# Will this change to a Trainium2 kernel pass its check?

The kernel runs 3 model parts in a row (t5enc, olmod, granited) on the 8 cores of one Trainium2 chip. It is written with Tile and Bass and kept as a source tree under src/, which a build step joins into one file. The check builds it, runs it in the instruction-level simulator with the race detector on, and compares the outputs with a reference. The source before the change passes.

## The change

~~~diff
--- a/src/schedule.py
+++ b/src/schedule.py
@@ -22,9 +22,9 @@
     F01 X2 F02 F03 X3 F04 O4 O5 X4 X5
 """
 FEED_FORWARD = """
-    sent load_down olmod.allocate olmod.load_qkv olmod.load_keys:12 olmod.rows
-    L1 G:0,2 C:2,3 G:2,4 C:4,5 G:4,5 olmod.load_values:1 L2 L3 G:5,7 J0 D0 part:0,0 sent L4 L5 G:7,9 first_rows sent
-    part:0,1 J1 olmod.masks G:9,11 olmod.keys:0 J2 G:11,13 olmod.load_values:5 olmod.keys:1 J3 I0 olmod.x
+    sent olmod.allocate olmod.load_qkv olmod.load_keys:12 olmod.rows
+    L1 G:0,2 C:2,3 G:2,4 C:4,5 G:4,5 olmod.load_values:1 J0 D0 part:0,0 sent L2 L3 G:5,8 first_rows sent
+    part:0,1 L4 L5 J1 olmod.masks G:8,11 olmod.keys:0 J2 G:11,13 olmod.load_values:5 olmod.keys:1 J3 I0 olmod.x
     olmod.turn_x olmod.keys:2 olmod.rotation olmod.queries olmod.keys:3 olmod.squares sent olmod.gain olmod.keys:4
     J4 olmod.keys:5 olmod.new_values olmod.load_values:10 olmod.no_tokens olmod.place_values J5 olmod.keys:6
     olmod.rotate olmod.tables olmod.keys:7,8 olmod.norm_qk olmod.keys:9 olmod.place_qk olmod.keys:10,11
--- a/src/t5enc/loads.py
+++ b/src/t5enc/loads.py
@@ -27,13 +27,10 @@
         L.w_o, ins["w_o"][:, :].rearrange("(r p j) n -> p r j n", p=P, j=2),
         L.w_o[:].rearrange("p (r j) n -> p r j n", j=2),
     )
-    s.run("t5_ffn", [
-        w_o,
-        *(hidden(L, n, m, name) for n in range(len(SLICES)) for m, name in enumerate(("w_gate", "w_up"))),
-    ])
-def down(L):
-    w = by_tile(L.ins["w_down"])
-    L.stream.run("t5_down", [Load(L.w_d, w[:, j, :], L.w_d[:, j, :], hold=1, lanes=5, piece=2048) for j in range(NF)])
+    w_d = by_tile(ins["w_down"])
+    down = [Load(L.w_d, w_d[:, j, :], L.w_d[:, j, :], piece=1024) for j in range(NF)]
+    first, second, last = ([hidden(L, n, m, name) for m, name in enumerate(("w_gate", "w_up"))] for n in range(3))
+    s.run("t5_ffn", [w_o, *first, *second, *down, *last])
 def hidden(L, n, m, name):
     lo, hi = SLICES[n]
     return Load(L.w_gu[n], by_tile(L.ins[name])[:, :, span(lo, hi - lo)], L.w_gu[n][:, m])
--- a/src/t5enc/steps.py
+++ b/src/t5enc/steps.py
@@ -98,7 +98,6 @@
     return {
         "F": lambda ij: up(*divmod(ij, 10)),
         "C": columns,
-        "load_down": lambda: loads.down(L),
         "sent": lambda: L.stream.payload_sent(),
         "L": lambda i: stats.ffn_row(L, i),
         "G": lambda n, m: ffn.ffn_unit(L, ORDER[n:m]),
~~~

## Review

The diff removes the function down from src/t5enc/loads.py and moves the w_down loads into the t5_ffn run between the second and the last gate and up slices, without hold and lanes and with piece 1024. What do Load, hold, lanes and the stream's run look like around that hunk?

~~~text
$ cat -n src/t5enc/loads.py | sed -n '1,60p'
1	from concourse import bass
2	from src.common.base import P
3	from src.common.layout import by_block, by_tile, span
4	from src.common.stream import Load
5	from src.t5enc.config import DC, HALF, HEADS, NB, NF, NT, SLICES, STRIP
6	def x_tile(L, i):
7	    return Load(L.x[i], L.ins["x"][i * P : (i + 1) * P, :])
8	def w_halves(L, name, which):
9	    src = by_block(L.ins[name][:, :], HALF)
10	    w = L.w_qkv[which]
11	    return [Load(w, src[h], w[:, span(h, 1, HALF), :]) for h in range(2)]
12	def first(L):
13	    s, (low, high) = L.stream, w_halves(L, "w_k", 1)
14	    gains = L.ins["g_a"][:].rearrange("(h p j) -> p h j", p=P, j=HALF)
15	    s.vectors("t5_gain", [(L.g_a, L.g_a[:].rearrange("p (h j) -> p h j", j=HALF), gains)])
16	    s.run("t5_x01", [x_tile(L, 0), x_tile(L, 1)])
17	    s.plain(low)
18	    s.run("t5_x2", [x_tile(L, 2)])
19	    s.plain(high)
20	def rest(L):
21	    s, ins = L.stream, L.ins
22	    s.run("t5_x35", [*(x_tile(L, i) for i in range(3, NT)), *w_halves(L, "w_q", 0), *w_halves(L, "w_v", 2)])
23	    strips = [Load(L.bias[h], bass.AP(ins["pos_bias"], h * NB, [[1, P], [1, STRIP]])) for h in range(HEADS)]
24	    with L.nc.allow_non_contiguous_dma(reason="256 gains, 2 per partition"):
25	        s.run("t5_bias", [*strips, Load(L.g_m, ins["g_m"][:].rearrange("(m p) -> p m", p=P))])
26	    w_o = Load(
27	        L.w_o, ins["w_o"][:, :].rearrange("(r p j) n -> p r j n", p=P, j=2),
28	        L.w_o[:].rearrange("p (r j) n -> p r j n", j=2),
29	    )
30	    s.run("t5_ffn", [
31	        w_o,
32	        *(hidden(L, n, m, name) for n in range(len(SLICES)) for m, name in enumerate(("w_gate", "w_up"))),
33	    ])
34	def down(L):
35	    w = by_tile(L.ins["w_down"])
36	    L.stream.run("t5_down", [Load(L.w_d, w[:, j, :], L.w_d[:, j, :], hold=1, lanes=5, piece=2048) for j in range(NF)])
37	def hidden(L, n, m, name):
38	    lo, hi = SLICES[n]
39	    return Load(L.w_gu[n], by_tile(L.ins[name])[:, :, span(lo, hi - lo)], L.w_gu[n][:, m])
40	def residual(L):
41	    x = L.ins["x"][:, :].rearrange("(i p) n -> p i n", p=P)
42	    L.stream.own(L.xs[:], x[:, :, bass.ds(L.kit.rank * DC, DC)])
~~~

These lines show that Load takes hold, lanes and piece and that w_d was loaded in a run of its own, t5_down; they do not show how run treats the three fields. Every use of w_d, SLICES, t5_down, t5_ffn, load_down and rest in src/ is asked next: where is w_d placed, and who reads it?

~~~text
$ grep -rnE 'w_d\b|w_down|SLICES|t5_down|t5_ffn|load_down|loads\.(rest|down|first)|w_gu' src
src/olmod/down.py:3:from src.common.exchange import SLICES
src/olmod/down.py:36:    L.ex.scatter("z", L.z_all[:], L.z_mine[:], SLICES)
src/olmod/config.py:41:    "w_down": (EVERY, None),
src/olmod/steps.py:59:        "load_down": lambda n: loads.down(L, n),
src/olmod/loads.py:45:    pairs, tail = by_block(L.ins["w_down"], 2), by_tile(L.ins["w_down"])
src/schedule.py:25:    sent load_down olmod.allocate olmod.load_qkv olmod.load_keys:12 olmod.rows
src/schedule.py:35:    load_gate_up:16 mix t5enc.part:1 t5enc.G:13,17 granited.allocate output t5enc.G:17,21 load_down:6 norm_y t5enc.G:21,22
src/common/exchange.py:9:SLICES = "R p (S f) -> S p R f"
src/granited/config.py:25:    "w_down": (None, None, EVERY),
src/granited/loads.py:9:        n: L.ins[n][l].rearrange("(r q t) n -> q r (t n)", r=8, t=4 if n == "w_down" else 2)
src/granited/loads.py:10:        for n in ("w_k", "w_v", "w_q", "w_gate", "w_up", "w_down")
src/granited/loads.py:31:        parts = [(slice(i, i + 1), rows["w_down"][:, 2 * n + i : 2 * n + i + 1]) for i in range(2)]
src/t5enc/down.py:3:from src.common.exchange import SLICES
src/t5enc/down.py:13:            hid, w = L.hid[i % N_HID][:, span(j, 1)], L.w_d[:, j, span(q, 1, WIDE)]
src/t5enc/down.py:20:    L.ex.scatter(("part", i, half), part_view(L, i)[rows], src, SLICES)
src/t5enc/config.py:18:SLICES = ((0, 2), (2, 4), (4, 5))
src/t5enc/config.py:30:    "w_down": (EVERY, None),
src/t5enc/plan.py:5:    DC, DH, HEADS, KT_D, N_HID, N_PB, N_PT, N_SN, N_XY, NEXT, NF, NT, SLICES, SSQ_GROUPS, STRIP, T, D,
src/t5enc/plan.py:34:    L.w_gu = [weights(f"w_gu{lo}", [2, KT_D, (hi - lo) * P]) for lo, hi in SLICES]
src/t5enc/plan.py:35:    L.w_d = down("w_d", [NF, D])
src/t5enc/plan.py:90:    return L.w_gu[n][:, half, k, (j - SLICES[n][0]) * P : (j + 1 - SLICES[n][0]) * P]
src/t5enc/steps.py:13:    loads.first(L)
src/t5enc/steps.py:23:    loads.rest(L)
src/t5enc/steps.py:101:        "load_down": lambda: loads.down(L),
src/t5enc/ffn.py:38:        pe=[*(L.w_gu[n] for n in sorted(slices)), *(L.xy[i] for i in sorted(tiles))],
src/t5enc/loads.py:5:from src.t5enc.config import DC, HALF, HEADS, NB, NF, NT, SLICES, STRIP
src/t5enc/loads.py:30:    s.run("t5_ffn", [
src/t5enc/loads.py:32:        *(hidden(L, n, m, name) for n in range(len(SLICES)) for m, name in enumerate(("w_gate", "w_up"))),
src/t5enc/loads.py:35:    w = by_tile(L.ins["w_down"])
src/t5enc/loads.py:36:    L.stream.run("t5_down", [Load(L.w_d, w[:, j, :], L.w_d[:, j, :], hold=1, lanes=5, piece=2048) for j in range(NF)])
src/t5enc/loads.py:38:    lo, hi = SLICES[n]
src/t5enc/loads.py:39:    return Load(L.w_gu[n], by_tile(L.ins[name])[:, :, span(lo, hi - lo)], L.w_gu[n][:, m])
~~~

src/t5enc/loads.py line 4 imports Load from src/common/stream, and the diff drops hold=1 and lanes=5 from the w_d loads. How does the stream order a run's pieces, what does it wait for before it overwrites a slot, and what does payload_sent do?

~~~text
$ cat -n src/common/stream.py | sed -n '1,80p'
1	from contextlib import nullcontext
2	from typing import Any, NamedTuple
3	class Load(NamedTuple):
4	    tile: Any
5	    src: Any
6	    part: Any = None
7	    piece: int | None = None
8	    hold: int = 0
9	    lanes: int = 0
10	class Stream:
11	    LANES = 10
12	    def __init__(self, tc):
13	        self.tc, self.nc = tc, tc.nc
14	        self.ring = [tc.alloc_semaphore(f"lane{n}") for n in range(self.LANES)]
15	        self.lanes, self.lane = self.LANES, -1
16	        self.payloads = tc.alloc_semaphore("payloads")
17	        self.log = []
18	    def run(self, name, loads):
19	        count, done, moves = [0] * self.LANES, {}, []
20	        for load in loads:
21	            self.lanes = load.lanes or self.lanes
22	            lane = self.lane = (self.lane + 1) % self.lanes
23	            moves.append((load, self.ring[lane], count[lane]))
24	            count[lane] += 16
25	            done.setdefault((self.ring[lane], count[lane]), []).append(load.tile)
26	        with self.tc.tile_critical(name=name, done=done) as section:
27	            for load, sem, before in moves:
28	                self._start(load, sem, before)
29	        self.log.append(section.name)
30	    def _start(self, load, sem, before):
31	        sp = self.nc.sync
32	        if load.hold:
33	            sp.wait_ge(self.payloads, load.hold)
34	        if before:
35	            sp.wait_ge(sem, before)
36	        out = load.tile[:] if load.part is None else load.part
37	        kw = {} if load.piece is None else {"max_dma_last_dim": load.piece}
38	        sp.dma_start(out=out, in_=load.src, **kw).then_inc(sem, 16)
39	    def plain(self, *loads):
40	        for load in loads:
41	            kw = {} if load.piece is None else {"max_dma_last_dim": load.piece}
42	            self.log.append(self.nc.sync.dma_start(out=load.part, in_=load.src, **kw).ins.name)
43	    def payload_sent(self):
44	        self.nc.gpsimd.nop().then_inc(self.payloads, 1)
45	    def vectors(self, name, moves, scattered=None):
46	        nc, sem = self.nc, self.tc.alloc_semaphore(name)
47	        tiles = list({id(t): t for t, _, _ in moves}.values())
48	        short = nc.allow_non_contiguous_dma(reason=scattered) if scattered else nullcontext()
49	        with short, self.tc.tile_critical(name=name, done={(sem, 16 * len(moves)): tiles}) as section:
50	            for _, part, src in moves:
51	                nc.scalar.dma_start(out=part, in_=src).then_inc(sem, 16)
52	        self.log.append(section.name)
53	    def own(self, out, src):
54	        self.log.append(self.nc.gpsimd.dma_start(out=out, in_=src).ins.name)
~~~

The grep places w_d at src/t5enc/plan.py line 35 through down and shows src/t5enc/down.py line 13 as a reader of it; src/common/stream.py lines 21 and 33 show that lanes stays set for later loads and hold waits on payloads. Where does plan.py place w_d, and which tiles share those bytes?

~~~text
$ cat -n src/t5enc/plan.py | sed -n '1,80p'
1	from src.common.arena import cut
2	from src.common.base import BF16, F32, KIB, N_CORES, P
3	from src.common.exchange import Block
4	from src.t5enc.config import (
5	    DC, DH, HEADS, KT_D, N_HID, N_PB, N_PT, N_SN, N_XY, NEXT, NF, NT, SLICES, SSQ_GROUPS, STRIP, T, D,
6	)
7	MIX_O = 0
8	PART_O = 0
9	SEND_O = 8 * KIB
10	XYRAW_O = 16 * KIB
11	SUM_O = 19 * KIB
12	ROWS_O = 20 * KIB
13	SST_O = ROWS_O + NT * DC * 2
14	LAND = 24 * KIB
15	SN_O = 0
16	PB_O = SN_O + N_SN * T * 4
17	PT_O = PB_O + N_PB * T * 2
18	JUNK_O = PT_O
19	SCRATCH = PT_O + N_PT * T * 2
20	def allocate(L):
21	    a = L.arena
22	    L.all_rows = L.nc.dram_tensor("t5_rows", [T, D], BF16)[:, :]
23	    e, f = a.zone("e"), a.zone("f")
24	    L.land, L.scratch = e("land", [LAND // 2]), f("scratch", [SCRATCH // 2])
25	    L.at_k = e.next
26	    w_k, w_q, w_v = (e(name, [KT_D, DC]) for name in ("w_k", "w_q", "w_v"))
27	    L.w_qkv = [w_q, w_k, w_v]
28	    L.xt, L.xyraw = cut(L.land, 0, [KT_D, T]), cut(L.land, XYRAW_O, [2, T])
29	    L.junk = cut(L.scratch, JUNK_O, [D])
30	    x, xy = a.zone("b"), a.zone("b")
31	    L.x = [x(f"x{i}", [D]) for i in range(NT)]
32	    L.xy = [xy(f"xy{i}", [16 * P]) for i in range(NT)]
33	    weights, down = a.zone("d"), a.zone("c")
34	    L.w_gu = [weights(f"w_gu{lo}", [2, KT_D, (hi - lo) * P]) for lo, hi in SLICES]
35	    L.w_d = down("w_d", [NF, D])
36	    attention(L, a.zone("a"))
37	    strips, ffn = a.zone("g"), a.zone("g")
38	    L.bias = [strips(f"bias{h}", [STRIP]) for h in range(HEADS)]
39	    feed_forward(L, ffn, a.zone("h"))
40	def attention(L, z):
41	    L.w_o = z("w_o", [KT_D, DC])
42	    L.qt, L.kt = z("qt", [2, T]), z("kt", [2, T])
43	    L.rb = z("rb", [T], F32)
44	    L.xs, L.xres = z("xs", [NT, DC]), z("xres", [2, T])
45	    L.mixq = [z(f"mixq{n}", [DC]) for n in range(2)]
46	    L.mixt = [z(f"mixt{n}", [2 * P]) for n in range(2)]
47	    L.xyp = [z(f"xyp{n}", [2 * P]) for n in range(N_XY)]
48	    L.sq = [z(f"sq{n}", [2 * P]) for n in range(N_XY)]
49	    L.ssqcol = [z(f"ssqcol{n}", [32]) for n in range(2)]
50	    L.ssqrow = [z(f"ssqrow{n}", [32 * len(group)]) for n, group in enumerate(SSQ_GROUPS)]
51	    L.v = z("v", [NT, HEADS, DH + 1])
52	    L.flip = z("flip", [P])
53	    L.g_a, L.g_af, L.g_m = z("g_a", [KT_D]), z("g_af", [KT_D], F32), z("g_m", [2])
54	    L.ssx, L.rstd, L.split = z("ssx", [NT], F32), z("rstd", [NT], F32), z("split", [NT, 2])
55	    L.nmax = z("nmax", [2 * 2 * NT], F32)
56	    L.rinv = z("rinv", [NT, HEADS], F32)
57	    z.next = z.hi - 32
58	    L.mhalf = z("mhalf", [1], F32)
59	def feed_forward(L, z, sums):
60	    L.hid = [z(f"hid{n}", [NF * P]) for n in range(N_HID)]
61	    L.gu = [z(f"gu{n}", [2 * P]) for n in range(3)]
62	    L.gl = [z(f"gl{n}", [P]) for n in range(3)]
63	    L.rb2 = [z(f"rb2_{n}", [P], F32) for n in range(N_HID)]
64	    L.sst = cut(L.land, SST_O, [2, 8, 32])
65	    L.sum, L.mine0 = cut(L.land, SUM_O, [DC], F32), cut(L.land, SST_O, [DC])
66	    L.ssq = [sums(f"ssq_in{n}", [8 * 32 * len(group)]) for n, group in enumerate(SSQ_GROUPS)]
67	    L.ssq2, L.rstd2, L.split2 = sums("ssq2", [NT, 8], F32), sums("rstd2", [NT], F32), sums("split2", [NT, 2])
68	def attention_banks(L):
69	    a = L.arena
70	    L.pt_bank, (L.o_bank,), L.s = a.fixed("t5enc exps"), a.fixed("t5enc products"), a.fixed("t5enc scores", 1024)
71	    L.ring = a.banks("t5enc attention")
72	def block(L):
73	    L.mix01 = L.arena.tile("mix01", [P, 2 * 8 * 2 * P], BF16, L.at_k)
74	    free = [L.land[:, LAND // 2 - 16 :], L.mix01[:]]
75	    return Block([*free, *(t[:] for t in (*L.xy, *L.ssq))], 2 * NT + len(SSQ_GROUPS) + 4)
76	def next_landing(L, n):
77	    return cut(L.ssq[0], 0, [n], F32)[0:N_CORES]
78	def late_landings(L):
79	    return [L.land[:, XYRAW_O // 2 : XYRAW_O // 2 + 16], L.all_rows]
80	def mix_view(L, i):
~~~

The printed lines of the grep give w_gu slices from SLICES at src/t5enc/config.py line 18 and the loads.rest caller at src/t5enc/steps.py line 23. The schedule reorders L, G, J and D against one another. At which step does steps.py call loads.rest?

~~~text
$ cat -n src/t5enc/steps.py | sed -n '1,80p'
1	from src.common.base import ACTF
2	from src.common.constants import reversal
3	from src.common.layout import span
4	from src.common.matmul import idle
5	from src.common.section import Counters
6	from src.t5enc import attn, down, ffn, loads, plan, qkv, stats, wo
7	from src.t5enc.config import DH, KT_D, NF, ORDER
8	def open_layer(L):
9	    nc = L.nc
10	    plan.allocate(L)
11	    L.ffn_counters = Counters(L.tc, "ffn", "pe", "dve", "act", "mul")
12	    L.ring = L.arena.banks("t5enc start")
13	    loads.first(L)
14	    L.const.first()
15	    nc.scalar.activation(out=L.junk[:, 0:1], in_=L.const.zeros[:, 0:1], func=ACTF.Exp)
16	    idle(nc, L.ring.bank(), L.const.zeros, 8)
17	    nc.gpsimd.memset(L.mhalf[:], -0.5)
18	    L.kit.rank = nc.gpsimd.partition_id()
19	    for col in L.ssqcol:
20	        nc.vector.memset(col[:], 0.0)
21	    nc.vector.memset(L.v[:, :, :, DH : DH + 1], 1.0)
22	    nc.vector.tensor_copy(L.g_af[:], L.g_a[:])
23	    loads.rest(L)
24	def late_constants(L):
25	    for ssq in L.ssq:
26	        L.nc.gpsimd.memset(ssq[:], 0.0)
27	    reversal(L.nc, L.flip[:])
28	    L.const.rest()
29	    loads.residual(L)
30	def start_steps(L):
31	    evacs, first = [], []
32	    def project_k(i):
33	        if i == 0:
34	            first.extend(L.ring.bank() for _ in range(2))
35	            qkv.first_k(L, first, 0, KT_D // 2)
36	        elif i == 1:
37	            qkv.first_k(L, first, KT_D // 2, KT_D)
38	            evacs.extend(lambda n=n, bank=bank: qkv.scale_qk(L, 1, n, bank) for n, bank in enumerate(first))
39	        else:
40	            evacs.append(qkv.project_qk(L, 1, i))
41	    return {
42	        "B": lambda n: idle(L.nc, L.ring.bank(), L.const.zeros, n),
43	        "T": lambda i: qkv.transpose_x(L, i),
44	        "U": lambda i: qkv.row_stats(L, i),
45	        "R": lambda i: stats.row_broadcast(L, L.split[:, i, :], L.rb[:, span(i, 1)]),
46	        "K": project_k,
47	        "E": lambda i: evacs.pop(0)(),
48	        "Q": lambda i: qkv.project_qk(L, 0, i)(),
49	        "V": lambda b: qkv.project_v(L, b)(),
50	    }
51	def attention_steps(L):
52	    def unit(u):
53	        attn.scores(L, u)
54	        attn.softmax(L, u)
55	    def transposes(u):
56	        attn.transpose_p(L, u, 0)
57	        attn.transpose_p(L, u, 1)
58	    def arrive_mix(i, hold=False):
59	        L.ex.arrive(("mix", i), [plan.mix_view(L, i)], hold)
60	    def mix(i):
61	        attn.transpose_mix(L, i)
62	        L.ex.send(("mix", i), plan.mix_view(L, i), L.mixt[i % 2][:])
63	        if i != 1:
64	            arrive_mix(i)
65	    return {
66	        "S": unit,
67	        "P": transposes,
68	        "A": lambda u: attn.attend(L, u),
69	        "N": lambda i: attn.normalize(L, i),
70	        "M": mix,
71	        "H": lambda i: arrive_mix(i, hold=True),
72	        "Y": lambda i: wo.residual_t(L, i),
73	        "V": lambda b: qkv.project_v(L, b)(),
74	        "Q": lambda i: qkv.project_qk(L, 0, i)(),
75	        "O": lambda i: wo.project_o(L, i),
76	        "X": lambda i: wo.send_xy(L, i),
77	    }
78	def feed_forward_steps(L):
79	    later = [lambda: None]
80	    def up(i, j):
~~~

The grep shows src/t5enc/ffn.py line 38 listing w_gu slices and xy tiles together under pe, and the diff moves the G units against the L rows. Which x rows and weight slices does each G unit need, and how are the units claimed and released?

~~~text
$ cat -n src/t5enc/ffn.py | sed -n '1,75p'
1	from src.common.base import ACTF, P
2	from src.common.evacuate import times
3	from src.common.matmul import accumulate
4	from src.t5enc.config import KT_D, N_HID, NF
5	from src.t5enc.plan import weights_of, xy_view
6	N_BANKS = 3
7	def gate_and_up(L, i, j, bank):
8	    xy = xy_view(L, i)
9	    for half in range(2):
10	        pairs = [(weights_of(L, half, k, j), xy[:, k // 2, k % 2 * P : (k % 2 + 1) * P]) for k in range(KT_D)]
11	        last = accumulate(L.nc, bank[:, half * P : (half + 1) * P], pairs)
12	    return last
13	def scale(L, gu, bank, rb2):
14	    return times(
15	        L.nc,
16	        gu[:].rearrange("p (h t) -> p h t", h=2),
17	        bank[:, 0 : 2 * P].rearrange("p (h t) -> p h t", h=2),
18	        rb2[:].unsqueeze(1).broadcast_to([P, 2, P]),
19	    )
20	def gelu(L, g, gu):
21	    return L.nc.scalar.activation(out=g[:], in_=gu[:, 0:P], func=ACTF.Gelu_apprx_tanh)
22	def multiply(L, i, j, g, gu):
23	    return times(L.nc, L.hid[i % N_HID][:, j * P : (j + 1) * P], g[:], gu[:, P : 2 * P])
24	def ffn_up(L, i, j):
25	    bank = L.ring.bank()
26	    gate_and_up(L, i, j, bank)
27	    n = NF * i + j
28	    gu, g = L.gu[n % 3], L.gl[n % 3]
29	    def activate():
30	        scale(L, gu, bank, L.rb2[i % N_HID])
31	        gelu(L, g, gu)
32	    return activate, lambda: multiply(L, i, j, g, gu)
33	def ffn_unit(L, todo):
34	    nc, n, c = L.nc, len(todo), L.ffn_counters
35	    banks = [L.ring.bank() for _ in range(min(n, N_BANKS, len(L.ring.places)))]
36	    tiles, slices = {i for i, j in todo}, {j // 2 for i, j in todo}
37	    done = dict(
38	        pe=[*(L.w_gu[n] for n in sorted(slices)), *(L.xy[i] for i in sorted(tiles))],
39	        dve=[*banks, *(L.rb2[i % N_HID] for i in sorted(tiles))],
40	        act=[],
41	        mul=[*L.gu[:n], *L.gl[:n], *(L.hid[i % N_HID] for i in sorted(tiles))],
42	    )
43	    with c.section(**{name: {n: whole} for name, whole in done.items()}):
44	        for k, (i, j) in enumerate(todo):
45	            if k >= len(banks):
46	                c.wait(nc.tensor, "dve", k - len(banks) + 1)
47	            c.step(gate_and_up(L, i, j, banks[k % len(banks)]), "pe")
48	        for k in range(n + 1):
49	            if k < n:
50	                gu = L.gu[k % 3]
51	                if k >= 3:
52	                    c.wait(nc.vector, "mul", k - 2)
53	                c.wait(nc.vector, "pe", k + 1)
54	                c.step(scale(L, gu, banks[k % len(banks)], L.rb2[todo[k][0] % N_HID]), "dve")
55	                c.wait(nc.scalar, "dve", k + 1)
56	                c.step(gelu(L, L.gl[k % 3], gu), "act")
57	            if k > 0:
58	                c.wait(nc.vector, "act", k)
59	                m = k - 1
60	                c.step(multiply(L, *todo[m], L.gl[m % 3], L.gu[m % 3]), "mul")
~~~

plan.py line 35 puts w_d in zone c, and ffn.py lines 36 to 41 show that a unit holds rb2 and hid by row modulo N_HID. Open hazards are an rb2 row read before its L step, another tile in zone c, and payload counts. What do SLICES, ORDER and N_HID on src/t5enc/config.py give for G:5,8 and G:8,11?

~~~text
$ cat -n src/t5enc/config.py | sed -n '1,55p'
1	from src.common.base import EVERY, N_CORES, P
2	T, D, FF = 768, 2048, 5120
3	NT = T // P
4	HEADS, DH = 4, 64
5	DC = D // N_CORES
6	FC = FF // N_CORES
7	KT_D = D // P
8	HALF = KT_D // 2
9	NF = FC // P
10	RMS_EPS = 1e-6
11	NB = 2 * T - 1
12	STRIP = T + (NT - 1) * P
13	N_SN, N_PB, N_PT = 2, 4, 8
14	N_XY = 3
15	N_HID = 5
16	NEXT = 48
17	DVE_ONLY = (1,)
18	SLICES = ((0, 2), (2, 4), (4, 5))
19	ORDER = [(1, j) for j in range(NF)] + [(i, j) for j in range(NF) for i in range(2, NT)]
20	SSQ_GROUPS = ((0,), (1,), (2, 3), (4, 5))
21	SPEC = {
22	    "w_q": (None, EVERY),
23	    "w_k": (None, EVERY),
24	    "w_v": (None, EVERY),
25	    "pos_bias": (EVERY, None),
26	    "w_o": (None, EVERY),
27	    "g_m": (EVERY,),
28	    "w_gate": (None, EVERY),
29	    "w_up": (None, EVERY),
30	    "w_down": (EVERY, None),
31	}
~~~

The steps.py hunk of the diff maps L to stats.ffn_row, and the schedule moves L2 and L3 behind D0, and L4 and L5 behind part:0,1; plan.py line 63 defines rb2. What does stats.ffn_row write?

~~~text
$ cat -n src/t5enc/stats.py | sed -n '1,60p'
1	from src.common.base import ALU, P
2	from src.common.matmul import column_to_rows
3	from src.common.norms import by_pow, two_summands
4	from src.t5enc.config import D, N_HID, RMS_EPS
5	from src.t5enc.plan import ssq_view
6	def rstd_of(L, ssq, rstd, split=None):
7	    by_pow(L.nc, rstd, ssq, RMS_EPS, D, L.mhalf[:, 0:1].broadcast_to([P, rstd.shape[1]]))
8	    if split is not None:
9	        two_summands(L.nc.gpsimd, split[:, :, 0], split[:, :, 1], rstd)
10	def row_broadcast(L, split, out_row):
11	    bank = L.ring.bank()
12	    column_to_rows(L.nc, bank[:, 0:P], [split[:, n : n + 1] for n in range(2)], L.const.ident[:])
13	    L.nc.vector.tensor_copy(out_row, bank[:, 0:P])
14	def ffn_columns(L, i):
15	    L.nc.vector.transpose(L.sst[:, i % 2], ssq_view(L, i))
16	def ffn_stats(L, i, tiles=1):
17	    lo, n = i % 2, 8
18	    part = L.sst[:, lo : lo + tiles, :, 0]
19	    while n > 1:
20	        n //= 2
21	        total = L.ssq2[:, i : i + tiles, n : 2 * n]
22	        L.nc.gpsimd.tensor_tensor(total, part[:, :, 0:n], part[:, :, n : 2 * n], ALU.add)
23	        part = total
24	    rstd_of(L, part[:, :, 0], L.rstd2[:, i : i + tiles], L.split2[:, i : i + tiles, :])
25	def ffn_row(L, i):
26	    row_broadcast(L, L.split2[:, i, :], L.rb2[i % N_HID][:])
~~~

The diff shows the changed hunk of src/schedule.py, but not the rest of that file. What is the full order of steps, which networks run before t5enc's feed forward, and who else is allocated there?

~~~text
$ cat -n src/schedule.py | sed -n '1,75p'
1	from src.common.handover import keep_rows
2	from src.common.order import see_all
3	from src.common.script import Runner
4	from src.granited import steps as granited
5	from src.granited.config import B as GRANITED_ROWS
6	from src.olmod import steps as olmod
7	from src.olmod.config import B as OLMOD_ROWS
8	from src.t5enc import plan
9	from src.t5enc import steps as t5enc
10	START = """
11	    B6 T0 U0 B1 T1 U1 B1 K0 T2 R0 K1 E0 R1 U2 E1 T3 K2 R2 E2 U3 T4 K3 R3 U4 E3 T5 K4 R4 K5 E4 U5
12	    R5 E5 Q0 V0
13	"""
14	ATTENTION = """
15	    S0 Q2 S1 Q1 P0 V5 S2 V1 P1 V4 S3 V3 P2 S4 V2 P3 S5 A0 Q3 A1 N0 P4 M0 A2 P5 S6 Q4 S7 A3 N1
16	    Q5 P6 M1 S8 A4 Y0 P7 A5 S9 N2 O0 P8 A6 X0 S10 H1 A7 M2 N3 P9 S11 O1
17	"""
18	LAST_ATTENTION = """
19	    A8 M3 A9 N4 P10 Y3 P11 X1 M4 A10 A11 F00 N5 O2 O3 M5
20	"""
21	FIRST_HIDDEN = """
22	    F01 X2 F02 F03 X3 F04 O4 O5 X4 X5
23	"""
24	FEED_FORWARD = """
25	    sent load_down olmod.allocate olmod.load_qkv olmod.load_keys:12 olmod.rows
26	    L1 G:0,2 C:2,3 G:2,4 C:4,5 G:4,5 olmod.load_values:1 L2 L3 G:5,7 J0 D0 part:0,0 sent L4 L5 G:7,9 first_rows sent
27	    part:0,1 J1 olmod.masks G:9,11 olmod.keys:0 J2 G:11,13 olmod.load_values:5 olmod.keys:1 J3 I0 olmod.x
28	    olmod.turn_x olmod.keys:2 olmod.rotation olmod.queries olmod.keys:3 olmod.squares sent olmod.gain olmod.keys:4
29	    J4 olmod.keys:5 olmod.new_values olmod.load_values:10 olmod.no_tokens olmod.place_values J5 olmod.keys:6
30	    olmod.rotate olmod.tables olmod.keys:7,8 olmod.norm_qk olmod.keys:9 olmod.place_qk olmod.keys:10,11
31	    olmod.scores olmod.load_values:12 olmod.late
32	"""
33	OLMOD = """
34	    load_output load_gate_up:4 softmax t5enc.D:1,0,2 weights values:0,10 t5enc.Z0 t5enc.D:1,2,4 values:10,12
35	    load_gate_up:16 mix t5enc.part:1 t5enc.G:13,17 granited.allocate output t5enc.G:17,21 load_down:6 norm_y t5enc.G:21,22
36	    residual t5enc.G:22,25 residual_rows t5enc.Z1 hidden granited.load_early down t5enc.D2
37	    granited.load_gate_up:0,3 granited.vectors granited.constants granited.keys:0,0,1,2 settle sum t5enc.part:2
38	    granited.own_gains granited.open_x
39	"""
40	GRANITED = """
41	    load_gate_up:0,7 load:0 t5enc.D3 t5enc.part:3 keys:0,3 olmod.norm first_x rope
42	    olmod.result:0 project:0 olmod.result:1 x attend:0 t5enc.Z2 t5enc.D4 load_x out:0 t5enc.Z3 t5enc.D5 mlp:0
43	    load_gate_up:1,7 tables idle:10 down:0 load:1 next:1 keys:1,0,1,2,3 idle:4 project:1 heard t5enc.part:4 t5enc.part:5
44	    attend:1 idle:16 out:1 t5enc.Z4 idle:16
45	    mlp:1 t5enc.Z5 load_gate_up:2,7 tables idle:10 down:1 load:2 next:2 t5enc.rows keys:2,0,1,2,3 idle:4 project:2
46	    attend:2 t5enc.W0 t5enc.W1 t5enc.W2 t5enc.W3 t5enc.W4 t5enc.W5 idle:9 out:2 idle:9 mlp:2 idle:9 down:2
47	"""
48	def program(kit, t5, ol, gr):
49	    ex, arena = kit.ex, kit.arena
50	    run = Runner({
51	        "t5enc": t5enc.steps(t5),
52	        "olmod": olmod.steps(ol) | {"x": lambda: keep_rows(kit.nc, plan.out_rows(t5, OLMOD_ROWS), ol.xn[:])},
53	        "granited": granited.steps(gr) | {"x": lambda: granited.take_x(gr, ol.res[0:GRANITED_ROWS, :])},
54	    })
55	    t5enc.open_layer(t5)
56	    ol.ss_all, gr.before = plan.next_landing(t5, 2 * OLMOD_ROWS), ol
57	    olmod.open_layer(ol)
58	    run("t5enc", START)
59	    t5enc.late_constants(t5)
60	    with ex.block(plan.block(t5)):
61	        plan.attention_banks(t5)
62	        run("t5enc", ATTENTION)
63	        t5.ring = arena.banks("t5enc last attention")
64	        run("t5enc", LAST_ATTENTION)
65	        t5.ring = arena.banks("t5enc first hidden")
66	        run("t5enc", FIRST_HIDDEN)
67	        t5.ring, t5.down_ring, t5.sums_ring = (arena.banks(f"t5enc {n}") for n in ("ffn", "down", "sums"))
68	        run("t5enc", FEED_FORWARD)
69	    t5.ring, t5.down_ring = arena.banks("t5enc late"), arena.banks("t5enc last")
70	    with ex.block(olmod.block(ol, plan.late_landings(t5), 2)):
71	        run("olmod", OLMOD)
72	    with ex.block(granited.block(gr, plan.late_landings(t5), 4)):
73	        run("granited", GRANITED)
74	        see_all(kit.tc, kit.nc.sync, kit.stream.log, ex.log)
75	        run("granited", "finish")
~~~

The lines of config.py, stats.py and schedule.py answer: ORDER index 7 is (4, 0), so G:5,8 takes row 4 before L4, while L4 writes rb2[4]. Open: another writer of rb2, other holders of zones c and g, and other users of hold and lanes. Which lines of src/ name these?

~~~text
$ grep -rnE 'rb2|zone\(|lanes=|hold=[0-9a-z]|payload|uninit|unwritten|nan|def (zone|cut|tile)|ffn_row' src
src/olmod/down.py:37:    L.stream.payload_sent()
src/olmod/down.py:55:    L.stream.payload_sent()
src/olmod/attn.py:57:    L.stream.payload_sent()
src/olmod/plan.py:13:    a, b, d, e, f = (L.arena.zone(z) for z in "abdef")
src/olmod/plan.py:27:    z = L.arena.zone("a")
src/olmod/plan.py:39:    masks(L, L.arena.zone("h", SENDS))
src/olmod/plan.py:53:    z = a.zone("a")
src/olmod/plan.py:61:    sends = a.zone("h", SENDS)
src/olmod/plan.py:79:    columns, z, over = a.zone("a"), a.zone("f"), a.zone("f")
src/olmod/loads.py:18:        Load(t, src, piece=PIECE, lanes=LANES, hold=QKV_HOLDS.get(n, 0)) for n, (t, src) in enumerate(zip(L.wqkv, srcs))
src/olmod/loads.py:26:        loads.append(Load(t, flat[:, n, :], hold=holds.get(n, 0), **how))
src/olmod/loads.py:29:    cached(L, L.kc, "k_past", L.at_keys, upto, KEY_HOLDS, dict(lanes=LANES, piece=PIECE))
src/olmod/loads.py:31:    cached(L, L.vc, "v_past", L.at_values, upto, {}, dict(lanes=LANES, piece=PIECE))
src/olmod/loads.py:42:        loads.append(Load(t, src, piece=PIECE, hold=GATE_UP_HOLDS.get(n, 0), lanes=LANES))
src/olmod/residual.py:24:    L.stream.payload_sent()
src/main.py:10:def tile_stack_t5enc_olmod_granited_kernel(tc, ins, outs):
src/common/kit.py:9:        self.const = Constants(tc.nc, arena.zone("shared"))
src/common/arena.py:12:    def tile(self, name, shape, dtype, at):
src/common/arena.py:15:    def zone(self, name, skip=0):
src/common/arena.py:41:    def tile(self, shape, dtype, name):
src/common/arena.py:47:def cut(tile, offset, shape, dtype=BF16):
src/common/stream.py:16:        self.payloads = tc.alloc_semaphore("payloads")
src/common/stream.py:33:            sp.wait_ge(self.payloads, load.hold)
src/common/stream.py:43:    def payload_sent(self):
src/common/stream.py:44:        self.nc.gpsimd.nop().then_inc(self.payloads, 1)
src/common/constants.py:6:        self.zeros = zone("zeros", [512])
src/common/constants.py:7:        self.ident, self.ident_f = zone("ident", [P]), zone("ident_f", [P], F32)
src/common/constants.py:8:        self.ones, self.ones_f = zone("ones", [P]), zone("ones_f", [P], F32)
src/granited/mlp.py:29:    L.stream.payload_sent()
src/granited/attn.py:65:    L.stream.payload_sent()
src/granited/plan.py:7:    a, b, c, d, e, f, g, h = (L.arena.zone(z) for z in "abcdefgh")
src/granited/loads.py:16:def tiles(L, l):
src/granited/loads.py:43:            when = dict(hold=HOLDS.get(n, 0), lanes=LANES.get(n, 0))
src/granited/residual.py:36:    L.stream.payload_sent()
src/t5enc/stats.py:25:def ffn_row(L, i):
src/t5enc/stats.py:26:    row_broadcast(L, L.split2[:, i, :], L.rb2[i % N_HID][:])
src/t5enc/plan.py:23:    e, f = a.zone("e"), a.zone("f")
src/t5enc/plan.py:30:    x, xy = a.zone("b"), a.zone("b")
src/t5enc/plan.py:33:    weights, down = a.zone("d"), a.zone("c")
src/t5enc/plan.py:36:    attention(L, a.zone("a"))
(52 lines in all)
~~~

The cut output shows stats.py line 26 as rb2's writer, granited as a user of zone c, and olmod setting its own lanes; other rb2 lines fell beyond 40. plan.py lines 37 to 63 put rb2 in zone g, as they do the bias strips. How does src/common/arena.py, listed in that grep, allocate a zone, and can a tile be read unwritten?

~~~text
$ cat -n src/common/arena.py | sed -n '1,60p'
1	from concourse import bass
2	from src.common.base import BF16, F32, P, bytes_of
3	from src.common.memory import ALIGN, BANK, BANKS, ZONES
4	class Arena:
5	    def __init__(self, sbuf, psum):
6	        self.sbuf, self.psum = sbuf, psum
7	        self.zones, at = {}, 0
8	        for name, size in ZONES:
9	            assert size % ALIGN == 0 or name == ZONES[-1][0], name
10	            self.zones[name] = (at, at + size)
11	            at += size
12	    def tile(self, name, shape, dtype, at):
13	        align = None if at % ALIGN else ALIGN
14	        return self.sbuf.tile(shape, dtype, name=name, offset=at, align_bytes=align)
15	    def zone(self, name, skip=0):
16	        lo, hi = self.zones[name]
17	        return Zone(self, lo + skip, hi)
18	    def bank(self, name, shape, dtype, n):
19	        return self.psum.tile(shape, dtype, name=name, offset=BANK * n)
20	    def banks(self, stage):
21	        return Ring(self.bank, BANKS[stage])
22	    def fixed(self, stage, columns=BANK // 4):
23	        return [self.bank(f"bank{n}", [P, columns], F32, n) for n in BANKS[stage]]
24	class Zone:
25	    def __init__(self, arena, lo, hi):
26	        self.arena, self.next, self.hi = arena, lo, hi
27	    def take(self, size):
28	        at = self.next
29	        self.next += -(-size // 32) * 32
30	        assert self.next <= self.hi, f"{self.next - self.hi} bytes too many"
31	        return at
32	    def __call__(self, name, shape, dtype=BF16, parts=P):
33	        return self.arena.tile(name, [parts, *shape], dtype, self.take(bytes_of(shape, dtype)))
34	    def slots(self, size, n):
35	        return [self.take(size) for _ in range(n)]
36	    def ring(self, shape, dtype=BF16, n=2):
37	        return Ring(self.arena.tile, self.slots(bytes_of(shape, dtype), n))
38	class Ring:
39	    def __init__(self, make, places):
40	        self.make, self.places, self.turn = make, list(places), 0
41	    def tile(self, shape, dtype, name):
42	        place = self.places[self.turn % len(self.places)]
43	        self.turn += 1
44	        return self.make(name, shape, dtype, place)
45	    def bank(self, name="bank"):
46	        return self.tile([P, BANK // 4], F32, name)
47	def cut(tile, offset, shape, dtype=BF16):
48	    flat = tile[:, offset // 2 : (offset + bytes_of(shape, dtype)) // 2]
49	    if dtype != BF16:
50	        flat = flat.bitcast(dtype)
51	    names = "abcd"[: len(shape)]
52	    if len(shape) == 1:
53	        return flat
54	    return flat.rearrange(f"p ({' '.join(names)}) -> p {' '.join(names)}", **dict(zip(names[1:], shape[1:])))
55	def backwards(ap):
56	    *outer, (step, n) = ap.ap
57	    return bass.AP(ap.tensor, ap.offset + (n - 1) * step, [*outer, [-step, n]])
~~~

The read of rb2[4] before its write has to be caught somewhere, and the outcome's name depends on where. Which lines of lib/ reject or report a read of a tile that has not been written or was handed over?

~~~text
$ grep -rnE '[Uu]ninit|unwritten|not (yet )?(been )?written|never written|before (it is |being )?writ|read before|[Rr]eleased tile|without a writ' lib/concourse
(library or docs, not printed)
~~~

The arena lines show tiles at fixed zone offsets and no check of a tile's first write; the grep in lib/ pointed to the check_uninitialized_reads setting at bass_interp_rust.pyi lines 453 to 465, which by default stops on unwritten or another tensor's bytes. How does the changed kernel run, given that row 4 is scaled before L4?

## Verdict

1. The change merges the w_down loads into t5_ffn, without hold=1 and lanes=5, and moves J0, D0, L2 to L5 and the G units.
2. Before, L2 L3 preceded G:5,7 and L4 L5 preceded G:7,9. config.py line 19 makes ORDER five entries of row 1, then rows 2, 3, 4, 5 for j=0: indices 5, 6, 7 and 8. Each row was broadcast first.
3. Now L2 L3 precede G:5,8, which includes index 7, (4, 0), while L4 follows part:0,1 on the next line.
4. N_HID is 5, so row 4 uses rb2[4 % 5] = rb2[4]. stats.py line 26 writes it in L4; rows 0 to 3 have other slots, and row 5 has slot 0. ffn.py line 54 reads rb2[4] in scale on the vector engine. Its waits count pe and mul steps, not L4.
5. plan.py lines 37 to 63 put rb2 and the bias strips in zone g, so the bytes are unwritten or a strip's. The simulator's default check stops on either. This weighs most: bad read.
6. Payload counts: the sent steps in the changed lines of the hunk stay three; holders in olmod are unchanged in the diff.
7. Open: zone c before w_d, the effect of piece 1024 on the increment of 16, lanes for loads after t5_ffn, further rb2 writers beyond the cut output, and whether the build objects first.

Forecast: bad read.

## The check

~~~text
tile_stack_t5enc_olmod_granited.py: 50 modules, 2306 lines
E   concourse.bass_interp.WorkerFailure: Worker process crashed during simulation: 1 (exit code 1), 2 (exit code 1), 3 (exit code 1), 4 (exit code 1), 5 (exit code 1), 6 (exit code 1), 7 (exit code 1), 8 (exit code 1)
E   Worker 1 raised RuntimeError: Attempt to read data for sbuf tensor rb2_4_180 (id: 84) accessed memory that's potentially conflicting with
E     - bias3_164 (debug: Some(OpDebugInfo(OpDebugInfoData { op_name: None, tensorizer_id: None, filename: Some("tile_stack_t5enc_olmod_granited.py"), lineno: Some(68), bass_funcname: Some("common_arena__Arena.tile"), kernel_name: Some("test_tile_stack_t5enc_olmod_granited:timed_kernel"), 
E    [len(self.mem_ids) = 335]
E   caused by RuntimeError: in instruction I-2448: OpDebugInfo(OpDebugInfoData { op_name: None, tensorizer_id: None, filename: Some("tile_stack_t5enc_olmod_granited.py"), lineno: Some(448), bass_funcname: Some("common_evacuate__times"), kernel_name: Some("test_tile_stack_t5enc_olmod_granited:timed_kernel"), 
E   (The other workers' errors are in this exception's `raised`, and on stderr.)
1 failed
~~~

## Finding the cause

The run ended with a read of rb2_4 that conflicts with bias3, in a times instruction, which fits row 4 scaled before L4. A patch has to put L4 ahead of G:5,8 or row 4 behind L4. What do C, L, J, D and part do in the rest of steps.py, and what must precede L4?

~~~text
$ cat -n src/t5enc/steps.py | sed -n '78,130p'
78	def feed_forward_steps(L):
79	    later = [lambda: None]
80	    def up(i, j):
81	        if j == 0:
82	            stats.ffn_columns(L, 0)
83	            stats.ffn_stats(L, 0)
84	        activate, gate = ffn.ffn_up(L, i, j)
85	        if j == 0:
86	            stats.ffn_row(L, 0)
87	        later.pop()()
88	        activate()
89	        later.append(gate)
90	        if j == 2:
91	            columns(1)
92	        if j == NF - 1:
93	            later.pop()()
94	    def columns(*tiles):
95	        for i in tiles:
96	            stats.ffn_columns(L, i)
97	        stats.ffn_stats(L, tiles[0], len(tiles))
98	    return {
99	        "F": lambda ij: up(*divmod(ij, 10)),
100	        "C": columns,
101	        "sent": lambda: L.stream.payload_sent(),
102	        "L": lambda i: stats.ffn_row(L, i),
103	        "G": lambda n, m: ffn.ffn_unit(L, ORDER[n:m]),
104	        "D": lambda i, *banks: down.down(L, i, *banks),
105	        "part": lambda i, *half: down.send(L, i, *half),
106	        "first_rows": lambda: down.first_rows(L),
107	        "J": lambda i: down.residual(L, i),
108	        "Z": lambda i, *part: down.total(L, i, *part),
109	        "I": lambda i: down.arrive_out(L),
110	        "rows": lambda: down.send_rows(L),
111	        "W": lambda i, *n: down.store_out(L, i, *n),
112	    }
113	def steps(L):
114	    return start_steps(L) | attention_steps(L) | feed_forward_steps(L)
~~~

The lines of stats.py 10 to 13 show that each L step takes a bank from L.ring, so moving L4 shifts the ring's turn ahead of G:5,8. How many banks do the rings t5enc ffn, down and sums hold, and where does zone c lie in the zone list?

~~~text
$ grep -rnE '"t5enc|"[a-h]", |ZONES|BANKS =|\("[a-h]"' src/common/memory.py
2:ZONES = (
4:    ("a", 35584),
5:    ("b", 24576),
6:    ("c", 20480),
7:    ("d", 40960),
8:    ("e", 49152),
9:    ("f", 24576),
10:    ("g", 11264),
11:    ("h", 3328),
14:BANKS = {
15:    "t5enc start": (3, 4, 5, 6, 7, 0, 1, 2),
16:    "t5enc exps": (0, 1),
17:    "t5enc products": (2,),
18:    "t5enc attention": (3,),
19:    "t5enc scores": (4, 6),
20:    "t5enc last attention": (4, 5, 6, 7, 3),
21:    "t5enc first hidden": (0, 1, 2, 3, 4, 5, 6, 7),
22:    "t5enc ffn": (0, 1, 2),
23:    "t5enc sums": (3,),
24:    "t5enc down": (5, 6, 7),
30:    "t5enc late": (7, 6),
31:    "t5enc last": (5, 6, 7, 4),
~~~

The message names rb2_4 and bias3, so the reader is the scale of row 4 and the missing write is its broadcast. The list of rb2 lines was cut at 40 before. Which lines of src/ write or read rb2?

~~~text
$ grep -rnE 'rb2\b|ffn_row|ffn_columns|ffn_stats' src
src/t5enc/stats.py:14:def ffn_columns(L, i):
src/t5enc/stats.py:16:def ffn_stats(L, i, tiles=1):
src/t5enc/stats.py:25:def ffn_row(L, i):
src/t5enc/stats.py:26:    row_broadcast(L, L.split2[:, i, :], L.rb2[i % N_HID][:])
src/t5enc/plan.py:63:    L.rb2 = [z(f"rb2_{n}", [P], F32) for n in range(N_HID)]
src/t5enc/steps.py:82:            stats.ffn_columns(L, 0)
src/t5enc/steps.py:83:            stats.ffn_stats(L, 0)
src/t5enc/steps.py:86:            stats.ffn_row(L, 0)
src/t5enc/steps.py:96:            stats.ffn_columns(L, i)
src/t5enc/steps.py:97:        stats.ffn_stats(L, tiles[0], len(tiles))
src/t5enc/steps.py:102:        "L": lambda i: stats.ffn_row(L, i),
src/t5enc/ffn.py:13:def scale(L, gu, bank, rb2):
src/t5enc/ffn.py:18:        rb2[:].unsqueeze(1).broadcast_to([P, 2, P]),
src/t5enc/ffn.py:30:        scale(L, gu, bank, L.rb2[i % N_HID])
src/t5enc/ffn.py:39:        dve=[*banks, *(L.rb2[i % N_HID] for i in sorted(tiles))],
src/t5enc/ffn.py:54:                c.step(scale(L, gu, banks[k % len(banks)], L.rb2[todo[k][0] % N_HID]), "dve")
~~~

stats.py line 26 is the one line of the list that writes rb2, ffn.py lines 30 and 54 read it, and C:4,5 ahead of G:4,5 gives L4 its split2; the ffn ring has three banks. What do residual, down and send, the steps now ahead of L2, take?

~~~text
$ cat -n src/t5enc/down.py | sed -n '1,60p'
1	from src.common.base import ALU, ENG, P
2	from src.common.evacuate import copier
3	from src.common.exchange import SLICES
4	from src.common.layout import span
5	from src.common.routes import on_rank0
6	from src.t5enc.config import D, DC, DVE_ONLY, N_HID, NEXT, NF
7	from src.t5enc.plan import out_rank0, out_slot, out_slots, out_view, part_out, part_view
8	WIDE = 512
9	def down(L, i, lo=0, hi=D // WIDE):
10	    for q in range(lo, hi):
11	        bank = (L.ring if i in DVE_ONLY else L.down_ring).bank()
12	        for j in range(NF):
13	            hid, w = L.hid[i % N_HID][:, span(j, 1)], L.w_d[:, j, span(q, 1, WIDE)]
14	            L.nc.tensor.matmul(bank[:], hid, w, start=j == 0, stop=j == NF - 1)
15	        out = part_out(L, i)[:, span(q, 1, WIDE // DC), :]
16	        copier(L.nc, 0 if i in DVE_ONLY else q + 1)(out, bank[:].rearrange("p (s c) -> p s c", c=DC))
17	def send(L, i, half=None):
18	    rows = {None: slice(0, P), 0: slice(0, NEXT), 1: slice(NEXT, P)}[half]
19	    src = part_out(L, i)[rows].rearrange("p s c -> p (s c)")
20	    L.ex.scatter(("part", i, half), part_view(L, i)[rows], src, SLICES)
21	def residual(L, i):
22	    bank = L.sums_ring.bank()
23	    for m in range(DC // P):
24	        L.nc.tensor.matmul(
25	            bank[:, span(m, 1)], L.xyraw[:, m, span(i, 1)], L.const.ident[:],
26	            start=m == 0, stop=m == 1, skip_group_check=True,
27	        )
28	    L.nc.scalar.copy(out_slot(L, i), bank[:, 0:DC])
29	def total(L, i, lo=0, hi=8):
30	    add(L, i, slice(0, P), lo, hi, out_slot(L, i))
31	def first_rows(L):
32	    rows = slice(0, NEXT)
33	    add(L, 0, rows, 0, 8, L.mine0[rows])
34	    L.ex.send(("out", 0), out_view(L), L.mine0[rows])
35	def add(L, i, rows, lo, hi, out):
36	    parts, x, y = part_view(L, i)[rows], out_slot(L, i)[rows], L.sum[rows]
37	    for r in range(lo, hi):
38	        L.nc.vector.tensor_tensor(out if r == 7 else y, y if r else x, parts[:, r, :], ALU.add)
39	def arrive_out(L):
40	    L.ex.arrive(("out", 0), [out_view(L)], hold=True)
41	def send_rows(L):
42	    dst = out_rank0(L)
43	    L.ex.to_rank0(("out", 1), lambda r: dst[r], out_slots(L), acquire=[L.all_rows])
44	def store_out(L, i, n=1):
45	    here = span(i, n)
46	    on_rank0(
47	        L.tc, ENG.SP, lambda: L.nc.sync.dma_start(out=L.out[here, :], in_=L.all_rows[here, :], max_dma_last_dim=512)
48	    )
~~~

The memory listing puts zone c at 20480 bytes and olmod's plan takes zones a, b, d, e, f and h by the earlier grep, so w_d meets no olmod tile there. stream.py line 21 keeps lanes for later loads. Do olmod's loads after t5_ffn set their own lanes?

~~~text
$ cat -n src/olmod/loads.py | sed -n '1,50p'
1	from itertools import islice
2	from src.common.base import BF16, KIB
3	from src.common.layout import by_block, by_partition, by_tile
4	from src.common.rope import angle_moves
5	from src.common.stream import Load
6	from src.olmod.config import D, DC, DOWN_HOLDS, FL, GATE_UP_HOLDS, GU, HD, HL, KEY_HOLDS, LANES, NG, NJ, NL, PIECE, QKV_HOLDS
7	def rows(L):
8	    ins, b, g = L.ins, L.row_b, L.row_g
9	    moves = angle_moves(b, ins, 64, 2)
10	    for k, name in ((2, "g_qn"), (4, "g_kn")):
11	        moves.append((b, b[:, k : k + 2, :], ins[name][:].rearrange("(o h e) -> o h e", o=1, h=HL)))
12	    moves += [(g, g[:, k, :], ins[name][:].unsqueeze(0)) for k, name in enumerate(("g_a2", "g_m2"))]
13	    L.stream.vectors("olmod_rows", moves)
14	def qkv(L):
15	    L.wqkv = [L.arena.tile(n, [128, DC * NL], BF16, at) for n, at in zip(("wq", "wk", "wv"), L.at_w)]
16	    srcs = (L.ins[n][:, :].rearrange("(p c) n -> p (c n)", p=128) for n in ("w_q", "w_k", "w_v"))
17	    L.stream.run("olmod_qkv", [
18	        Load(t, src, piece=PIECE, lanes=LANES, hold=QKV_HOLDS.get(n, 0)) for n, (t, src) in enumerate(zip(L.wqkv, srcs))
19	    ])
20	def groups(L, name):
21	    return L.ins[name].rearrange("b h s e -> (b h s e)").rearrange("(g p f) -> p g f", g=NG, p=128)
22	def cached(L, tiles, name, places, upto, holds, how):
23	    flat, loads = groups(L, name), []
24	    for n in range(len(tiles), upto):
25	        tiles.append(t := L.arena.tile(f"{name}{n}", [128, NJ * HD], BF16, places[n]))
26	        loads.append(Load(t, flat[:, n, :], hold=holds.get(n, 0), **how))
27	    L.stream.run(f"olmod_{name}{upto}", loads)
28	def keys(L, upto):
29	    cached(L, L.kc, "k_past", L.at_keys, upto, KEY_HOLDS, dict(lanes=LANES, piece=PIECE))
30	def values(L, upto):
31	    cached(L, L.vc, "v_past", L.at_values, upto, {}, dict(lanes=LANES, piece=PIECE))
32	def output(L):
33	    L.wo = L.arena.tile("wo", [128, DC, NL], BF16, L.at_out)
34	    L.stream.run("olmod_wo", [Load(L.wo, by_partition(L.ins["w_o"]), piece=PIECE)])
35	def gate_up(L, upto):
36	    loads = []
37	    for n in range(len(L.wg + L.wu) // GU, upto):
38	        k, m = divmod(n, 2)
39	        t = L.arena.tile(f"{'gu'[m]}{k}", [128, GU, FL], BF16, L.at_gate_up[n])
40	        (L.wg, L.wu)[m].extend(t[:, j, :] for j in range(GU))
41	        src = by_block(L.ins[("w_gate", "w_up")[m]], GU)[k]
42	        loads.append(Load(t, src, piece=PIECE, hold=GATE_UP_HOLDS.get(n, 0), lanes=LANES))
43	    L.stream.run(f"olmod_gate_up{upto}", loads)
44	def down_parts(L):
45	    pairs, tail = by_block(L.ins["w_down"], 2), by_tile(L.ins["w_down"])
46	    L.wd, L.wd_tiles, places = [[None] * 4 for _ in range(2)], [[], []], iter(L.at_down)
47	    def part(name, shape, half, at):
48	        L.wd_tiles[half].append(t := L.arena.tile(name, [128, *shape], BF16, at))
49	        return t
50	    for half, f0, src in ((0, 0, pairs[0]), (0, 2, pairs[1]), (1, 0, pairs[2]), (1, 2, tail[:, 6:7, :])):
~~~

olmod/loads.py lines 18 to 42 set their own lanes for qkv, keys, values and gate_up, while output at line 34 inherits them, and down.py lines 9 to 24 read none of rb2. No line read shows another fault in the new loads. Does the kernel pass once L4 precedes G:5,8?

The message names a read of rb2_4 in the times instruction while its bytes last belonged to bias3; both are in zone g (plan.py lines 37 to 63). ffn.py line 54 multiplies row i by rb2[i % 5], and stats.py line 26, the L step, is the writer of that tile. ORDER (config.py line 19) puts (2,0), (3,0), (4,0), (5,0) at indices 5 to 8. The old schedule ran G:5,7 after L2 L3 and G:7,9 after L4 L5. The change widened the first unit to G:5,8, which takes (4,0), but moved L4 to the next line, after part:0,1. So row 4 is scaled with rb2_4 before the L step that writes it.

~~~diff
--- a/src/schedule.py
+++ b/src/schedule.py
@@ -23,8 +23,8 @@
 """
 FEED_FORWARD = """
     sent olmod.allocate olmod.load_qkv olmod.load_keys:12 olmod.rows
-    L1 G:0,2 C:2,3 G:2,4 C:4,5 G:4,5 olmod.load_values:1 J0 D0 part:0,0 sent L2 L3 G:5,8 first_rows sent
-    part:0,1 L4 L5 J1 olmod.masks G:8,11 olmod.keys:0 J2 G:11,13 olmod.load_values:5 olmod.keys:1 J3 I0 olmod.x
+    L1 G:0,2 C:2,3 G:2,4 C:4,5 G:4,5 olmod.load_values:1 J0 D0 part:0,0 sent L2 L3 L4 G:5,8 first_rows sent
+    part:0,1 L5 J1 olmod.masks G:8,11 olmod.keys:0 J2 G:11,13 olmod.load_values:5 olmod.keys:1 J3 I0 olmod.x
     olmod.turn_x olmod.keys:2 olmod.rotation olmod.queries olmod.keys:3 olmod.squares sent olmod.gain olmod.keys:4
     J4 olmod.keys:5 olmod.new_values olmod.load_values:10 olmod.no_tokens olmod.place_values J5 olmod.keys:6
     olmod.rotate olmod.tables olmod.keys:7,8 olmod.norm_qk olmod.keys:9 olmod.place_qk olmod.keys:10,11
~~~

The kernel likely passes: rb2_4 is written by L4 before G:5,8 reads it, row 5 is first read in G:8,11 after L5, and C:4,5 precedes both. What remains uncertain is the effect of the merged w_down loads with piece 1024.

~~~text
tile_stack_t5enc_olmod_granited.py: 50 modules, 2306 lines
Relative error of output 0 in the simulator: 4.475e-03
Relative error of output 1 in the simulator: 6.726e-03
Relative error of output 2 in the simulator: 7.566e-03
1 passed
~~~

## Why

In src/schedule.py the change widened the unit G:5,7 to G:5,8 and moved L4 to the following line, behind part:0,1. ORDER in src/t5enc/config.py has (4, 0) at index 7, so that unit scales row 4 in src/t5enc/ffn.py line 54 with rb2[4], which L4 writes through src/t5enc/stats.py line 26. The changed kernel stopped in a times instruction: its read of rb2_4 was reported as potentially conflicting with bias3, also in zone g. The patch moved L4 alone, ahead of G:5,8, and kept the merged w_down loads; that kernel passed. In these runs the kernel failed where the schedule placed a G unit that scales row 4 before L4, and passed where the L steps of rows 1 to 5 each preceded the first G unit that scales that row.

Read before the verdict: src/t5enc/loads.py:1-60, src/common/stream.py:1-80, src/t5enc/plan.py:1-80, src/t5enc/steps.py:1-80, src/t5enc/ffn.py:1-75, src/t5enc/config.py:1-55, src/t5enc/stats.py:1-60, src/schedule.py:1-75, src/common/arena.py:1-60.
